# Will this change to a Trainium2 kernel pass its check?

The kernel runs 3 model parts in a row (ditl, santa, persimmon) on the 8 cores of one Trainium2 chip. It is written with Tile and Bass and kept as a source tree under src/, which a build step joins into one file. The check builds it, runs it in the instruction-level simulator with the race detector on, and compares the outputs with a reference. The source before the change passes.

## The change

~~~diff
--- a/src/common/loom.py
+++ b/src/common/loom.py
@@ -1,18 +1,31 @@
-from collections import deque
+from dataclasses import dataclass
 WARM_FROM = 2.0
+@dataclass
+class Entry:
+    scope: str
+    work: object
+    after: tuple
 class Loom:
     def __init__(self, nc, warm):
-        self.nc, self.warm, self.backlog, self.reached, self.clock = nc, warm, deque(), {}, 0.0
+        self.nc, self.warm, self.backlog, self.reached, self.clock = nc, warm, [], {}, 0.0
         self.last_copy = None
-    def later(self, scope, work):
-        self.backlog.append((scope, work))
-    def _piece(self):
-        scope, work = self.backlog[0]
-        with self.nc.named_scope(scope):
-            item = next(work, None)
+    def later(self, scope, work, after=(), low=False):
+        entry = Entry(scope, work, after)
+        at = len(self.backlog) if low else sum(not e.low for e in self.backlog)
+        entry.low = low
+        self.backlog.insert(at, entry)
+    def _due(self, entry):
+        mark, us = entry.after or (None, 0)
+        return mark is None or mark in self.reached and self.clock >= self.reached[mark] + us
+    def _piece(self, force=False):
+        entry = next((e for e in self.backlog if self._due(e)), self.backlog[0] if force and self.backlog else None)
+        if entry is None:
+            return None
+        with self.nc.named_scope(entry.scope):
+            item = next(entry.work, None)
         if item is None:
-            self.backlog.popleft()
-            self.reached[scope] = self.clock
+            self.backlog.remove(entry)
+            self.reached[entry.scope] = self.clock
             return 0.0
         if isinstance(item, str):
             self.reached[item] = self.clock
@@ -20,22 +33,27 @@
         self.clock += item
         return item
     def space(self, us):
-        while us > 0 and self.backlog:
-            us -= self._piece()
+        while us > 0 and (piece := self._piece()) is not None:
+            us -= piece
         return us
     def fill(self, us):
         us = self.space(us)
+        if us > 0:
+            self.clock += us
         if us > WARM_FROM:
             self.warm(us - WARM_FROM / 2)
-            self.clock += us
-    def run(self, work, gap):
+    def spend(self, us):
+        self.clock += us
+    def run(self, work, gap, own=False):
         for item in work:
             if item == 0:
                 self.fill(gap)
+            elif own:
+                self.spend(item)
     def until(self, mark):
         while mark not in self.reached:
             assert self.backlog, f"nothing in the backlog reaches {mark}"
-            self._piece()
+            self._piece(force=True)
     def wait(self, mark, us):
         self.until(mark)
         self.fill(us - (self.clock - self.reached[mark]))
--- a/src/program.py
+++ b/src/program.py
@@ -13,8 +13,8 @@
         self.env, arena = env, env.arena
         self.pool = stack.enter_context(env.tc.tile_pool(name="small", bufs=1))
         banks = {
-            "s1": (0, 1, 2), "s2": (3, 4, 5), "work": (4, 5), "pv": (6,), "wide": (0, 1, 2, 3), "chain": (7,),
-            "late": (4, 5, 6, 7), "values": (6, 7), "early": (5,),
+            "s1": (0, 1, 2), "s2": (3, 4, 5), "work": (4, 5), "pv": (6,), "wide": (0, 1, 2), "chain": (7,),
+            "late": (4, 5, 6, 7), "values": (6, 7), "early": (5,), "own": (6, 3), "write": (6, 7),
         }
         self.roles = {name: Banks(arena, firsts, name) for name, firsts in banks.items()}
         self.scratch = {
--- a/src/santa/run.py
+++ b/src/santa/run.py
@@ -1,3 +1,5 @@
+from itertools import chain
+from src.common.loom import braid
 from src.ditl import mlp as d_mlp
 from src.ditl.config import GROUPS as D_GROUPS
 from src.persimmon import attend as p_attend
@@ -38,23 +40,23 @@
             env.stream.wait_for(arrived)
             s_load.weight(env, "w_up")
             p_load.keys(env)
+            loom.reached["s.loads"] = loom.clock
         loom.later("s.attn", s_attend.attend(env, roles, p.pool, p.scratch["s"], load_rest))
-        for c in range(SEQS // CHUNK):
-            loom.later("p.keys", p_attend.flip_keys(env, roles["work"], c))
-        loom.later("s.up_bias", fold.up_bias(env, roles["work"], p.s_columns))
-    if name == "a":
+        p.flips = chain.from_iterable(p_attend.flip_keys(env, roles["work"], c) for c in range(SEQS // CHUNK))
+        loom.later("s.up_bias", fold.up_bias(env, roles["work"], p.s_columns), after=("s.attn", 0), low=True)
         loom.wait("s.attn.a", 7)
+        loom.later("s.o.b", s_out.project_out(env, roles["own"], p.s["b"]), after=("s.attn.b", 7))
     else:
         loom.until("s.o.b")
+        loom.until("s.up_bias")
 def output(p, name):
     env, loom, banks, g = p.env, p.env.loom, p.roles["chain"], p.s[name]
     if name == "a":
-        loom.run(s_out.project_out(env, banks, g), 0.5)
+        loom.run(s_out.project_out(env, banks, g), 0.5, own=True)
     else:
         loom.later("s.up.a", s_mlp.up(env, p.roles["wide"], p.plain, p.s["a"]))
     s_out.spread(env, banks, p.pool, p.s_columns, g)
     if name == "a":
-        loom.later("s.o.b", s_out.project_out(env, p.roles["work"], p.s["b"]))
         loom.until("s.o.b")
         return
     probe = env.nc.gpsimd.tensor_copy(env.take("s_probe")[:], env["s_h_b"][:1, 0, 0, :1])
@@ -63,16 +65,16 @@
     p_load.weights(env)
     p_load.tables(env)
 def up(p, name):
-    env, loom, late = p.env, p.env.loom, p.roles["late"]
+    env, loom, banks = p.env, p.env.loom, p.roles["write"]
     if name == "a":
-        loom.later("s.up.b", s_mlp.up(env, p.roles["wide"], p.line, p.s["b"]))
+        loom.later("s.up.b", braid(s_mlp.up(env, p.roles["wide"], p.line, p.s["b"]), p.flips, 3))
         env.fill(1)
         for i in range(2):
-            d_mlp.write(env, late, D_GROUPS[i], i)
+            d_mlp.write(env, banks, D_GROUPS[i], i)
             loom.space(8)
     else:
         loom.space(12)
-        d_mlp.write(env, late, D_GROUPS[2], 2)
+        d_mlp.write(env, banks, D_GROUPS[2], 2)
     loom.until(f"s.up.{name}")
     if name == "b":
         p_load.output_weights(env)
~~~

## Review

The diff rewrites the backlog of src/common/loom.py and src/santa/run.py newly imports braid from it, while no hunk defines braid. Does src/common/loom.py already define braid, and what do its remaining lines do with yielded items?

~~~text
$ cat -n src/common/loom.py | sed -n '1,70p'
1	from collections import deque
2	WARM_FROM = 2.0
3	class Loom:
4	    def __init__(self, nc, warm):
5	        self.nc, self.warm, self.backlog, self.reached, self.clock = nc, warm, deque(), {}, 0.0
6	        self.last_copy = None
7	    def later(self, scope, work):
8	        self.backlog.append((scope, work))
9	    def _piece(self):
10	        scope, work = self.backlog[0]
11	        with self.nc.named_scope(scope):
12	            item = next(work, None)
13	        if item is None:
14	            self.backlog.popleft()
15	            self.reached[scope] = self.clock
16	            return 0.0
17	        if isinstance(item, str):
18	            self.reached[item] = self.clock
19	            return 0.0
20	        self.clock += item
21	        return item
22	    def space(self, us):
23	        while us > 0 and self.backlog:
24	            us -= self._piece()
25	        return us
26	    def fill(self, us):
27	        us = self.space(us)
28	        if us > WARM_FROM:
29	            self.warm(us - WARM_FROM / 2)
30	            self.clock += us
31	    def run(self, work, gap):
32	        for item in work:
33	            if item == 0:
34	                self.fill(gap)
35	    def until(self, mark):
36	        while mark not in self.reached:
37	            assert self.backlog, f"nothing in the backlog reaches {mark}"
38	            self._piece()
39	    def wait(self, mark, us):
40	        self.until(mark)
41	        self.fill(us - (self.clock - self.reached[mark]))
42	def braid(main, side, every=1):
43	    for i, item in enumerate(main):
44	        yield item
45	        if i % every == every - 1:
46	            extra = next(side, None)
47	            if extra is not None:
48	                yield extra
49	    yield from side
~~~

braid does exist at src/common/loom.py:42-49, and it exhausts its side generator after its main one. The run.py hunks move flip_keys into that side. How does src/santa/run.py order attend, fold.up_bias, project_out and up?

~~~text
$ cat -n src/santa/run.py | sed -n '1,80p'
1	from src.ditl import mlp as d_mlp
2	from src.ditl.config import GROUPS as D_GROUPS
3	from src.persimmon import attend as p_attend
4	from src.persimmon import load as p_load
5	from src.persimmon import out as p_out
6	from src.persimmon import rows as p_rows
7	from src.persimmon.config import CHUNK, SEQS
8	from src.program import EXP_AND_LN
9	from src.santa import attend as s_attend
10	from src.santa import fold, project
11	from src.santa import load as s_load
12	from src.santa import mlp as s_mlp
13	from src.santa import out as s_out
14	from src.santa.config import DOWN_ORDER
15	def enter(p, name):
16	    env, loom, work, pool, s = p.env, p.env.loom, p.roles["chain"], p.pool, p.s[name]
17	    if name == "a":
18	        for tile in ("s_k", "s_v", "s_q", "s_xf"):
19	            env.take(tile)
20	        env.nc.gpsimd.memset(env["s_v"][:, :, 128:129], 1.0)
21	    d_mlp.finish(env, work, pool, p.d[name])
22	    env.fill(0.5)
23	    project.spread(env, work, pool, s)
24	    project.residual(env, p.s_columns, s)
25	    if name == "a":
26	        project.bias_diagonals(env)
27	    project.keys_and_values(env, work, s)
28	    if name == "b":
29	        loom.until("d.down.c")
30	        d_mlp.finish(env, work, pool, p.d["c"])
31	    else:
32	        loom.later("s.q.a", project.queries(env, p.roles["wide"], s))
33	def attention(p, name):
34	    env, loom, roles = p.env, p.env.loom, p.roles
35	    if name == "a":
36	        env.nc.scalar.preload_act_table_set(EXP_AND_LN)
37	        def load_rest(arrived):
38	            env.stream.wait_for(arrived)
39	            s_load.weight(env, "w_up")
40	            p_load.keys(env)
41	        loom.later("s.attn", s_attend.attend(env, roles, p.pool, p.scratch["s"], load_rest))
42	        for c in range(SEQS // CHUNK):
43	            loom.later("p.keys", p_attend.flip_keys(env, roles["work"], c))
44	        loom.later("s.up_bias", fold.up_bias(env, roles["work"], p.s_columns))
45	    if name == "a":
46	        loom.wait("s.attn.a", 7)
47	    else:
48	        loom.until("s.o.b")
49	def output(p, name):
50	    env, loom, banks, g = p.env, p.env.loom, p.roles["chain"], p.s[name]
51	    if name == "a":
52	        loom.run(s_out.project_out(env, banks, g), 0.5)
53	    else:
54	        loom.later("s.up.a", s_mlp.up(env, p.roles["wide"], p.plain, p.s["a"]))
55	    s_out.spread(env, banks, p.pool, p.s_columns, g)
56	    if name == "a":
57	        loom.later("s.o.b", s_out.project_out(env, p.roles["work"], p.s["b"]))
58	        loom.until("s.o.b")
59	        return
60	    probe = env.nc.gpsimd.tensor_copy(env.take("s_probe")[:], env["s_h_b"][:1, 0, 0, :1])
61	    env.stream.wait_for(probe.ins.name)
62	    s_load.weight(env, "w_down")
63	    p_load.weights(env)
64	    p_load.tables(env)
65	def up(p, name):
66	    env, loom, late = p.env, p.env.loom, p.roles["late"]
67	    if name == "a":
68	        loom.later("s.up.b", s_mlp.up(env, p.roles["wide"], p.line, p.s["b"]))
69	        env.fill(1)
70	        for i in range(2):
71	            d_mlp.write(env, late, D_GROUPS[i], i)
72	            loom.space(8)
73	    else:
74	        loom.space(12)
75	        d_mlp.write(env, late, D_GROUPS[2], 2)
76	    loom.until(f"s.up.{name}")
77	    if name == "b":
78	        p_load.output_weights(env)
79	def first_down(p):
80	    env, loom, wide, work = p.env, p.env.loom, p.roles["wide"], p.roles["late"]
~~~

The diff drops the mark p.keys, reorders flip_keys and changes the banks under roles. Which lines of src wait on loom marks, queue work, or take banks by role name?

~~~text
$ grep -rnE 'loom\.|p\.keys|roles\[|\.until\(|\.later\(|Banks\(|last_copy|\.reached|flips|env\.fill' src
src/ditl/mlp.py:31:    env.fill(0.5)
src/ditl/mlp.py:37:    env.fill(0.5)
src/ditl/run.py:20:    env, work = p.env, p.roles["work"]
src/ditl/run.py:34:    env, work, wide, pool = p.env, p.roles["work"], p.roles["wide"], p.pool
src/ditl/run.py:37:    p.columns_of_x, p.own_x = d_first.columns(env, wide, pool), d_first.own_columns(env, (p.roles["pv"], p.roles["chain"]))
src/ditl/run.py:49:    env, work, wide, pool, columns = p.env, p.roles["work"], p.roles["wide"], p.pool, p.d_columns
src/ditl/run.py:69:    env.loom.later("d.attn", d_attend.attend(env, p.roles, pool, p.scratch["d"]))
src/ditl/run.py:70:    env.fill(4)
src/ditl/run.py:75:        loom.wait("d.attn.a", 9)
src/ditl/run.py:77:        loom.until("d.attn.c")
src/ditl/run.py:78:        env.fill(5)
src/ditl/run.py:79:        loom.later("d.up.a", d_mlp.up(env, p.roles["wide"], p.plain, p.d["a"]))
src/ditl/run.py:81:    env, work, g = p.env, p.roles["chain" if name == "a" else "late"], OUT_GROUPS[name]
src/ditl/run.py:91:        env.loom.until("d.up.a")
src/ditl/run.py:93:    env, loom, wide, work, s_cols = p.env, p.env.loom, p.roles["wide"], p.roles["work"], p.s_columns
src/ditl/run.py:96:    loom.later("d.down.a", braid(d_mlp.down(env, wide, p.d["a"]), p.folded, 2))
src/ditl/run.py:97:    loom.later("d.up.b", d_mlp.up(env, wide, p.plain, p.d["b"]))
src/ditl/run.py:98:    loom.later("d.down.b", d_mlp.down(env, wide, p.d["b"]))
src/ditl/run.py:100:        loom.later(f"d.up.{name}", d_mlp.up(env, wide, p.line, p.d[name]))
src/ditl/run.py:101:        loom.later(f"d.down.{name}", d_mlp.down(env, wide, p.d[name]))
src/ditl/attend.py:54:    shift, units = attention.row_shift(env, roles["s2"]), []
src/ditl/attend.py:58:    fillers = [(("shift", 0), queries_or_keys(env, roles["early"], GROUPS[1], 0, False)), (("third", 0), values(env, roles["values"]))]
src/ditl/out.py:13:        env.loom.run(turn_rows(env, banks, mixed[:, :, at : at + part.own], f"d_mixed_{part.name}", rows, part.own), 0.3)
src/ditl/out.py:15:    arrived(env.loom.last_copy)
src/ditl/out.py:16:    env.fill(0.4)
src/ditl/out.py:20:        env.fill(1.2 if m + each == K else 0)
src/schedule.py:30:        yield f"d.down.{name}", lambda: loom.wait(f"d.down.{name}", 8)
src/schedule.py:40:    yield "p.out", lambda: loom.until(f"s.down.{DOWN_ORDER[-1]}")
src/schedule.py:44:    env.loom = Loom(env.nc, warmer(env, program.roles["pv"]))
src/common/norm.py:27:    env.fill(0.3)
src/common/norm.py:33:    env.fill(0.12 * k_tiles)
src/common/norm.py:35:    env.fill(0.3)
src/common/loom.py:5:        self.nc, self.warm, self.backlog, self.reached, self.clock = nc, warm, deque(), {}, 0.0
src/common/loom.py:6:        self.last_copy = None
src/common/loom.py:15:            self.reached[scope] = self.clock
src/common/loom.py:18:            self.reached[item] = self.clock
src/common/loom.py:36:        while mark not in self.reached:
src/common/loom.py:40:        self.until(mark)
src/common/loom.py:41:        self.fill(us - (self.clock - self.reached[mark]))
src/common/env.py:22:        self.loom.fill(us)
(93 lines in all)
~~~

run.py:42-48 showed p.keys as a scope queued after s.attn; the 40 listed lines stop at env.py:22, so the list is incomplete. Which lines of src/persimmon use roles, banks by name, marks, or the flip_keys product?

~~~text
$ grep -rnE 'flip_keys|p_kt|roles\[|Banks\(|loom\.(wait|until|later|run|space)|last_copy|yield' src/persimmon
src/persimmon/run.py:7:    env, work = p.env, p.roles["late"]
src/persimmon/run.py:21:    env, work, pool = p.env, p.roles["late"], p.pool
src/persimmon/attend.py:7:def flip_keys(env, banks, c):
src/persimmon/attend.py:16:    yield cost(CHUNK * BLOCKS, P)
~~~

run.py:42-43 queued flip_keys directly behind s.attn, and run.py:71-75 gives d_mlp.write a bank set that the diff changes from late to write. What does arena.py do when a tile is placed or taken?

~~~text
$ cat -n src/common/arena.py | sed -n '1,75p'
1	from dataclasses import dataclass
2	from concourse import bass, mybir
3	SBUF_BYTES = 200 * 1024
4	BANK_BYTES = 2048
5	BANKS = 8
6	ALIGN = 32
7	@dataclass(frozen=True)
8	class Region:
9	    name: str
10	    shape: tuple
11	    dtype: object
12	    first: str
13	    last: str
14	    at: int
15	    @property
16	    def bytes(self):
17	        n = mybir.dt.size(self.dtype)
18	        for extent in self.shape[1:]:
19	            n *= extent
20	        return -(-n // ALIGN) * ALIGN
21	def check_plan(regions, stages):
22	    when, placed = {s: i for i, s in enumerate(stages)}, []
23	    for r in regions:
24	        lo, hi, end = when[r.first], when[r.last], r.at + r.bytes
25	        assert lo <= hi and end <= SBUF_BYTES, r
26	        for other, a, b, x, y in placed:
27	            assert other != r.name and not (a < end and r.at < b and x <= hi and lo <= y), f"{r.name} meets {other}"
28	        placed.append((r.name, r.at, end, lo, hi))
29	class Arena:
30	    def __init__(self, tc, stack, regions, stages):
31	        self.regions = {r.name: r for r in regions}
32	        check_plan(regions, stages)
33	        self.when, self.now = {s: i for i, s in enumerate(stages)}, 0
34	        self.strays = set()
35	        self.sbuf = stack.enter_context(tc.tile_pool(name="arena", bufs=1))
36	        self.psum = stack.enter_context(tc.tile_pool(name="banks", bufs=1, space=bass.MemoryType.PSUM))
37	    def enter(self, stage):
38	        assert self.when[stage] >= self.now, f"{stage} comes too late"
39	        self.now = self.when[stage]
40	    def check(self, name):
41	        r = self.regions[name]
42	        if not self.when[r.first] <= self.now <= self.when[r.last]:
43	            stage = next(s for s, i in self.when.items() if i == self.now)
44	            self.strays.add(f"{name} lives {r.first}..{r.last}, used in {stage}")
45	    def take(self, name):
46	        self.check(name)
47	        r = self.regions[name]
48	        return self.sbuf.tile(list(r.shape), r.dtype, name=name, offset=r.at)
49	    def bank(self, first, shape, dtype, name):
50	        return self.psum.tile(shape, dtype, name=name, offset=first * BANK_BYTES)
51	class Banks:
52	    def __init__(self, arena, firsts, name):
53	        self.arena, self.firsts, self.name, self.turn = arena, firsts, name, 0
54	    def next(self, shape, dtype=mybir.dt.float32):
55	        first = self.firsts[self.turn % len(self.firsts)]
56	        self.turn += 1
57	        return self.arena.bank(first, shape, dtype, self.name)
58	class Slots:
59	    def __init__(self, arena, names):
60	        self.arena, self.names, self.turn = arena, names, 0
61	    def next(self, shape=None, dtype=None):
62	        r = self.arena.regions[self.names[self.turn % len(self.names)]]
63	        self.arena.check(r.name)
64	        self.turn += 1
65	        return self.arena.sbuf.tile(list(shape or r.shape), dtype or r.dtype, name=r.name, offset=r.at)
~~~

arena.py:49-57 showed that a role hands out banks in turn by fixed offset, and arena.py:42-44 records tiles used outside their stages. The diff gives d_mlp.write banks 6 and 7. What is held open in a bank across env.fill at src/ditl/mlp.py:31 and 37?

~~~text
$ cat -n src/ditl/mlp.py | sed -n '1,55p'
1	from src.common import exchange
2	from src.common.env import ACT
3	from src.common.flip import columns_to_rows
4	from src.common.geometry import CORES, OWN, P
5	from src.common.linear import add_blocks, features_by_tokens
6	from src.ditl import modulation
7	from src.ditl.config import K, M, OUT_GROUPS
8	def up(env, banks, line, g):
9	    env.take(f"d_hid_{g.name}")
10	    hid, w = lambda: env[f"d_hid_{g.name}"], lambda: env["d_w_up"]
11	    whole = next(x for x in OUT_GROUPS.values() if g.tiles[0] in x.tiles)
12	    at = OWN * (g.tiles[0] - whole.tiles[0])
13	    h = lambda: env[f"d_h_{whole.name}"]
14	    for m in range(M):
15	        ps, bias = banks.next([P, g.cols]), env["d_bias"]
16	        def evacuate():
17	            return env.nc.scalar.activation(hid()[:, m, :], ps[:], ACT.Gelu_apprx_tanh, bias=bias[:, 3 + m : 4 + m])
18	        pair = lambda k: (w()[:, k, m * P : (m + 1) * P], h()[:, :, k, at : at + g.own])
19	        yield from line.product(ps, K, pair, g.cols, [w(), h()], [hid(), bias], "scalar", evacuate)
20	def down(env, banks, g):
21	    env.take(f"d_part_{g.name}")
22	    weight, act = lambda k, m: env["d_w_down"][:, k, m * P : (m + 1) * P], lambda k: env[f"d_hid_{g.name}"][:, k, :]
23	    def evacuate(m, ps):
24	        copy = env.nc.scalar.copy if m % 2 else env.nc.vector.tensor_copy
25	        copy(env[f"d_part_{g.name}"][:, :, m, :], ps[:].rearrange("p (r t) -> p r t", r=CORES))
26	    yield from features_by_tokens(env, banks, weight, M, range(K), act, g.cols, evacuate)
27	    exchange.scatter_columns(env, f"d_parts_{g.name}", env[f"d_part_{g.name}"][:])
28	def finish(env, banks, pool, g):
29	    n, x, y = g.own, env["d_xf"][:, :, g.mine], env.take(f"d_y_{g.name}")
30	    ps = add_blocks(env, banks, f"d_parts_{g.name}", K * n)
31	    env.fill(0.5)
32	    modulation.add_gated(env, y[:], x, ps[:].rearrange("p (k t) -> p k t", k=K), n, 5)
33	def write(env, banks, g, i):
34	    n, y = len(g.tiles), env[f"d_y_{g.name}"]
35	    rows, every = env.take(f"d_yrows{i % 2}")[: g.own, :], f"d_every{i}"
36	    ps = columns_to_rows(env, banks, lambda c: y[:, c, :], g.own, K)
37	    env.fill(0.5)
38	    env.nc.scalar.copy(rows, ps[:])
39	    exchange.gather(env, every, rows, "R (j i) n -> S (R i) j n", j=n)
40	    out = env.outs[0][g.first : g.first + g.cols, :].rearrange("(j p) n -> p j n", p=P)
41	    env.nc.gpsimd.dma_start(out=out, in_=env[every][:])
~~~

The persimmon grep placed flip_keys at src/persimmon/attend.py:7-16 and showed no reader of a p.keys mark in that folder. The diff delays flip_keys into the s.up.b braid. Which tiles does flip_keys take, read and write, and what else in that file depends on it?

~~~text
$ cat -n src/persimmon/attend.py | sed -n '1,45p'
1	from concourse import mybir
2	from src.common.env import ACT, ALU, BF16, F32
3	from src.common.geometry import P
4	from src.common.linear import cost
5	from src.persimmon.config import BLOCKS, CHUNK, FRAME, SCALE, SEQS
6	X = mybir.AxisListType.X
7	def flip_keys(env, banks, c):
8	    nc, rows, half = env.nc, env[f"p_keys{c}"], CHUNK // 2
9	    cols = env.take(f"p_keys{c}")
10	    halves = [banks.next([P, half, BLOCKS, P], BF16) for _ in range(2)]
11	    for b in range(CHUNK):
12	        for block in range(BLOCKS):
13	            nc.tensor.transpose(halves[b // half][:, b % half, block, :], rows[:, b, block, :], env["ident"][:])
14	    nc.vector.tensor_copy(cols[:, :half, :, :], halves[0][:])
15	    nc.scalar.copy(cols[:, half:, :, :], halves[1][:])
16	    yield cost(CHUNK * BLOCKS, P)
17	def pairs_of_q(env, banks):
18	    nc, out, v_cols = env.nc, env["p_q_pairs"], env.take("p_v_cols")
19	    for block in range(BLOCKS):
20	        at = slice(block * P, (block + 1) * P)
21	        ps = banks.next([P, 2, SEQS], BF16)
22	        nc.tensor.transpose(ps[:, 0, :], env["p_qk"][:, 0, at], env["ident"][:SEQS, :SEQS])
23	        nc.tensor.transpose(ps[:, 1, :], env["p_v_rows"][:, at], env["ident"][:SEQS, :SEQS])
24	        for h in range(2):
25	            rows = slice(64 * h, 64 * h + 64)
26	            nc.vector.tensor_copy(out[rows, block, h, :SEQS], ps[rows, 0, :])
27	        nc.vector.tensor_copy(v_cols[:, block, :], ps[:, 1, :])
28	def scores(env, banks, pool):
29	    nc, q, out = env.nc, env["p_q_pairs"], env["p_s_cols"]
30	    ps = banks.next([P, BLOCKS, 2, FRAME])
31	    for b in range(SEQS):
32	        for block in range(BLOCKS):
33	            keys = env[f"p_keys{b // CHUNK}"][:, b % CHUNK, block, :]
34	            nc.tensor.matmul(ps[:, block, :, b], lhsT=keys, rhs=q[:, block, :, b], start=True, stop=True)
35	    env.fill(0.4)
36	    nc.vector.tensor_copy(out[:, :, :, :SEQS], ps[:, :, :, :SEQS])
37	    prod = pool.tile([SEQS, 4, 64], F32, name="p_prod")
38	    qkv = env["p_qk"]
39	    nc.vector.tensor_mul(prod[:].rearrange("f h e -> f (h e)"), qkv[:, 0, :], qkv[:, 1, :])
40	    rows = pool.tile([SEQS, 4], F32, name="p_new_rows")
41	    nc.vector.tensor_reduce(rows[:], prod[:], axis=X, op=ALU.add)
42	    new = env["p_s_new"]
43	    for h in range(2):
44	        nc.vector.tensor_copy(new[64 * h : 64 * h + SEQS, :], rows[:].rearrange("f (c h) -> f h c", h=2)[:, h, :])
45	def softmax(env, banks, pool):
~~~

The wide grep pointed to src/schedule.py:30-44 for the stage order and the warmer on the pv role. Since flip_keys moves between stages, which stages run in what order, and where are the strays of arena.py:44 judged?

~~~text
$ cat -n src/schedule.py | sed -n '1,70p'
1	from concourse import mybir
2	from src.common import consts
3	from src.common.loom import Loom
4	from src.common.warm import warmer
5	from src.ditl import run as ditl
6	from src.ditl.plan import regions as d_regions
7	from src.persimmon import run as persimmon
8	from src.persimmon.plan import regions as p_regions
9	from src.program import Program
10	from src.santa import run as santa
11	from src.santa.config import DOWN_ORDER
12	from src.santa.plan import regions as s_regions
13	ORDERED = {getattr(mybir.EngineType, name) for name in ("PE", "Activation", "DVE", "Pool", "SP")}
14	STAGES = (
15	    "start", "d.mod", "d.attn.a", "d.out.a", "d.attn.b", "d.out.b", "d.attn.c", "d.out.c", "d.down.a", "d.fin.a", "d.down.b",
16	    "d.fin.b", "s.attn.a", "s.out.a", "s.attn.b", "s.out.b", "s.up.a", "s.up.b", "s.down.5", "p.qkv", "p.attn", "p.out", "s.down.2", "end",
17	)
18	def regions():
19	    return consts.regions() + d_regions() + s_regions() + p_regions()
20	def steps(p):
21	    loom = p.env.loom
22	    yield "start", lambda: ditl.load_first(p)
23	    yield "start", lambda: ditl.first_norm(p)
24	    yield "d.mod", lambda: ditl.modulate(p)
25	    for name, group in (("a", "a"), ("c", "bc")):
26	        yield f"d.attn.{name}", lambda: ditl.attention(p, name)
27	        yield f"d.out.{name}", lambda: ditl.output(p, group)
28	    yield "d.down.a", lambda: ditl.plan_mlp(p)
29	    for name in "ab":
30	        yield f"d.down.{name}", lambda: loom.wait(f"d.down.{name}", 8)
31	        yield f"d.fin.{name}", lambda: santa.enter(p, name)
32	    for name in "ab":
33	        yield f"s.attn.{name}", lambda: santa.attention(p, name)
34	        yield f"s.out.{name}", lambda: santa.output(p, name)
35	    for name in "ab":
36	        yield f"s.up.{name}", lambda: santa.up(p, name)
37	    yield "s.down.5", lambda: santa.first_down(p)
38	    yield "p.qkv", lambda: persimmon.rows(p)
39	    yield "p.attn", lambda: persimmon.attention(p)
40	    yield "p.out", lambda: loom.until(f"s.down.{DOWN_ORDER[-1]}")
41	    yield "s.down.2", lambda: santa.last_down(p)
42	def run(env, stack):
43	    program = Program(env, stack)
44	    env.loom = Loom(env.nc, warmer(env, program.roles["pv"]))
45	    with env.tc.manual_schedule(engines=ORDERED):
46	        for stage, step in steps(program):
47	            env.arena.enter(stage)
48	            with env.nc.named_scope(stage):
49	                step()
50	    assert not env.arena.strays, "\n".join(sorted(env.arena.strays))
~~~

mlp.py:36-38 holds one bank tile across env.fill(0.5); flip_keys rewrites p_keys and schedule.py:14-50 judges strays. Open hazards: width of the write tile in bank 7, line.product on three wide banks, project_out b meeting spread a. Where in src/common are bank tiles, product and their counts set?

~~~text
$ grep -rnE '\.next\(|^class |def product|def columns_to_rows|def features_by_tokens|def warmer|semaphore|wait_ge|wait_op|then_inc|firsts|% [0-9a-z]|deps|critical|last_copy =' src/common
src/common/flip.py:4:    ps = banks.next([P, blocks, n], BF16)
src/common/flip.py:8:def columns_to_rows(env, banks, cols, n, blocks):
src/common/flip.py:9:    ps = banks.next([n, blocks * P], BF16)
src/common/pace.py:12:class Pace:
src/common/norm.py:20:    ps = banks.next([P, n])
src/common/line.py:3:class Line:
src/common/line.py:6:        self.filled = [env.tc.alloc_semaphore(f"{name}_filled{i}") for i in range(RING)]
src/common/line.py:7:        self.emptied = {e: [env.tc.alloc_semaphore(f"{name}_{e}{i}") for i in range(RING)] for e in ("scalar", "vector")}
src/common/line.py:8:    def product(self, ps, n, pair, columns, reads, writes, engine, evacuate):
src/common/line.py:13:        with env.tc.tile_critical(name=self.name, done=done) as self.section:
src/common/line.py:17:            last.then_inc(filled, 1)
src/common/line.py:18:            getattr(env.nc, engine).wait_ge(filled, 1)
src/common/line.py:19:            evacuate().then_inc(emptied, 1)
src/common/line.py:21:class Plain:
src/common/line.py:24:    def product(self, ps, n, pair, columns, reads, writes, engine, evacuate):
src/common/warm.py:3:def warmer(env, banks):
src/common/warm.py:5:        ps = banks.next([P, P])
src/common/arena.py:8:class Region:
src/common/arena.py:29:class Arena:
src/common/arena.py:51:class Banks:
src/common/arena.py:52:    def __init__(self, arena, firsts, name):
src/common/arena.py:53:        self.arena, self.firsts, self.name, self.turn = arena, firsts, name, 0
src/common/arena.py:55:        first = self.firsts[self.turn % len(self.firsts)]
src/common/arena.py:58:class Slots:
src/common/arena.py:62:        r = self.arena.regions[self.names[self.turn % len(self.names)]]
src/common/loom.py:3:class Loom:
src/common/loom.py:6:        self.last_copy = None
src/common/loom.py:45:        if i % every == every - 1:
src/common/geometry.py:6:class Group:
src/common/stream.py:3:class Stream:
src/common/stream.py:6:        self.sems = [env.tc.alloc_semaphore(f"load{i}") for i in range(DEPTH)]
src/common/stream.py:12:        with env.tc.tile_critical(name=f"load{self.turn}", done={(sem, 16 * len(parts)): [tile[:]]}) as section:
src/common/stream.py:14:                (engine or env.nc.sync).dma_start(out=out, in_=source).then_inc(sem, 16)
src/common/columns.py:3:class Columns:
src/common/columns.py:17:        ps = banks.next([P, self.rows], BF16)
src/common/env.py:8:class Env:
src/common/linear.py:21:def features_by_tokens(env, banks, weight, k_tiles, m_tiles, act, cols, evacuate):
src/common/linear.py:23:        ps = banks.next([P, cols])
src/common/linear.py:27:    ps = banks.next([P, m_tiles, n])
src/common/linear.py:35:    ps, recv = banks.next([P, n]), env[name][:].rearrange("p r k t -> p r (k t)")
(52 lines in all)
~~~

flip.py:9 shows the write tile is BF16 of blocks times P columns, so its width in bank 7 rests on K. line.py:6-19 shows a ring of semaphores inside critical sections. What is RING, and what orders reuse of a bank when wide has three?

~~~text
$ cat -n src/common/line.py | sed -n '1,40p'
1	from src.common.linear import accumulating, cost
2	RING = 4
3	class Line:
4	    def __init__(self, env, name):
5	        self.env, self.name, self.turn = env, name, 0
6	        self.filled = [env.tc.alloc_semaphore(f"{name}_filled{i}") for i in range(RING)]
7	        self.emptied = {e: [env.tc.alloc_semaphore(f"{name}_{e}{i}") for i in range(RING)] for e in ("scalar", "vector")}
8	    def product(self, ps, n, pair, columns, reads, writes, engine, evacuate):
9	        env = self.env
10	        filled, emptied = self.filled[self.turn % RING], self.emptied[engine][self.turn % RING]
11	        self.turn += 1
12	        done = {(filled, 1): [ps[:], *(t[:] for t in reads)], (emptied, 1): [ps[:], *(t[:] for t in writes)]}
13	        with env.tc.tile_critical(name=self.name, done=done) as self.section:
14	            for i in range(n):
15	                lhsT, rhs = pair(i)
16	                last = env.nc.tensor.matmul(ps[:], lhsT=lhsT, rhs=rhs, start=i == 0, stop=i == n - 1)
17	            last.then_inc(filled, 1)
18	            getattr(env.nc, engine).wait_ge(filled, 1)
19	            evacuate().then_inc(emptied, 1)
20	        yield cost(n, columns)
21	class Plain:
22	    def __init__(self, env):
23	        self.env = env
24	    def product(self, ps, n, pair, columns, reads, writes, engine, evacuate):
25	        yield from accumulating(self.env, ps[:], n, pair, columns)
26	        evacuate()
~~~

line.py:2-19 gives RING four and repeated waits for count one; with three banks product n+3 takes the bank of n before n+4 takes its semaphores. stream.py:6-14 also rings semaphores, and flip_keys now follows the loads of run.py:62-64. When may stream.py reuse the semaphore of a p_keys load?

~~~text
$ cat -n src/common/stream.py | sed -n '1,40p'
1	from concourse import mybir
2	DEPTH = 12
3	class Stream:
4	    def __init__(self, env):
5	        self.env, self.turn, self.gate = env, 0, None
6	        self.sems = [env.tc.alloc_semaphore(f"load{i}") for i in range(DEPTH)]
7	    def wait_for(self, name):
8	        self.gate = name
9	    def load(self, tile, *parts, engine=None):
10	        env, sem = self.env, self.sems[self.turn % DEPTH]
11	        self.turn += 1
12	        with env.tc.tile_critical(name=f"load{self.turn}", done={(sem, 16 * len(parts)): [tile[:]]}) as section:
13	            for out, source in parts:
14	                (engine or env.nc.sync).dma_start(out=out, in_=source).then_inc(sem, 16)
15	        if self.gate is not None:
16	            wait = mybir.DependencyInfo(mybir.DependencyClass.Sync, mybir.DependencyReason.DATA)
17	            env.tc.add_manual_dep(section, self.gate, wait, reason="a load held back for an exchange")
18	            self.gate = None
19	    def columns(self, tile, source, width=512):
20	        width = min(width, tile.shape[2])
21	        cuts = range(0, tile.shape[2], width)
22	        self.load(tile, *((tile[:, :, c : c + width], source[:, :, c : c + width]) for c in cuts))
~~~

stream.py:10 takes the 12 semaphores in turn, and stream.py itself writes no wait on the earlier reader; the gate is the one dependency that it adds by hand. flip_keys now follows run.py:62-64. How many loads do p_load.keys, weights and tables make, and what are SEQS, CHUNK and BLOCKS?

~~~text
$ grep -rnE 'stream|load\(|^def (keys|weights|tables|output_weights)|^    for .*:$|^[A-Z][A-Z_, 0-9]* = |p_keys' src/persimmon
src/persimmon/config.py:1:WIDTH = 2048
src/persimmon/config.py:2:K = WIDTH // 128
src/persimmon/config.py:3:SEQS = 48
src/persimmon/config.py:4:HEADS = 4
src/persimmon/config.py:5:BLOCKS = 2
src/persimmon/config.py:6:OWN = HEADS * 64
src/persimmon/config.py:7:FRAME = 64
src/persimmon/config.py:8:EPS = 1e-5
src/persimmon/config.py:9:SCALE = 0.125
src/persimmon/config.py:10:TURNED = 16
src/persimmon/config.py:11:CHUNK = 6
src/persimmon/config.py:12:COLUMNS = (("persimmon_g_a", 16), ("persimmon_b_a", 16), ("persimmon_b_o", 2))
src/persimmon/config.py:13:SHARDS = {
src/persimmon/rows.py:8:QK = 2 * HEADS
src/persimmon/rows.py:17:    env.stream.wait_for(copy.ins.name)
src/persimmon/rows.py:24:    for lo, hi in ((0, 2), (2, 3)):
src/persimmon/rows.py:51:    for part, x, y in zip(parts, (lo, hi, hi, lo), (cos, sin, cos, sin)):
src/persimmon/plan.py:4:TABLE = (
src/persimmon/plan.py:7:    ("p_keys0", (P, 6, 2, 128), BF16, "s.attn.a", "p.attn", 195936),
src/persimmon/plan.py:8:    ("p_keys1", (P, 6, 2, 128), BF16, "s.attn.a", "p.attn", 73728),
src/persimmon/plan.py:9:    ("p_keys2", (P, 6, 2, 128), BF16, "s.attn.a", "p.attn", 182176),
src/persimmon/plan.py:10:    ("p_keys3", (P, 6, 2, 128), BF16, "s.attn.a", "p.attn", 185696),
src/persimmon/plan.py:11:    ("p_keys4", (P, 6, 2, 128), BF16, "s.attn.a", "p.attn", 188768),
src/persimmon/plan.py:12:    ("p_keys5", (P, 6, 2, 128), BF16, "s.attn.a", "p.attn", 154272),
src/persimmon/plan.py:13:    ("p_keys6", (P, 6, 2, 128), BF16, "s.attn.a", "p.attn", 85504),
src/persimmon/plan.py:14:    ("p_keys7", (P, 6, 2, 128), BF16, "s.attn.a", "p.attn", 200832),
src/persimmon/attend.py:6:X = mybir.AxisListType.X
src/persimmon/attend.py:7:def flip_keys(env, banks, c):
src/persimmon/attend.py:8:    nc, rows, half = env.nc, env[f"p_keys{c}"], CHUNK // 2
src/persimmon/attend.py:9:    cols = env.take(f"p_keys{c}")
src/persimmon/attend.py:11:    for b in range(CHUNK):
src/persimmon/attend.py:19:    for block in range(BLOCKS):
src/persimmon/attend.py:31:    for b in range(SEQS):
src/persimmon/attend.py:33:            keys = env[f"p_keys{b // CHUNK}"][:, b % CHUNK, block, :]
src/persimmon/attend.py:43:    for h in range(2):
src/persimmon/attend.py:49:    for block in range(BLOCKS):
src/persimmon/attend.py:58:    for block in range(BLOCKS):
src/persimmon/attend.py:65:    for block in range(BLOCKS):
src/persimmon/attend.py:69:    for block in range(BLOCKS):
src/persimmon/attend.py:77:    for block in range(BLOCKS):
(57 lines in all)
~~~

The last grep showed eight p_keys tiles, each living s.attn.a to p.attn (plan.py:7-14), with SEQS 48, CHUNK 6 and BLOCKS 2; it did not show the load counts of p_load.keys, weights and tables. The stage hazard of flip_keys closes on read lines; the width of write's tile in bank 7 and the reuse of stream semaphores stay open. Does the check on the changed kernel pass?

## Verdict

1. The change moves flip_keys from behind s.attn into the s.up.b braid, queues project_out b before spread a, cuts wide to banks 0-2 and gives write banks 6 and 7.
2. Before, the backlog was first in, first out (loom.py:9-20). Now s.attn stays ahead while it is unfinished, so project_out b takes banks 6 and 3 after attention; run.py adds until("s.up_bias") before s.up.a.
3. Write holds ps across env.fill(0.5) (mlp.py:36-38), where flips may now run. Flips use work, banks 4 and 5; write uses 6 and 7, so neither takes the other's slot. The warmer needs more than 2 us (loom.py:28), so that fill cannot open pv bank 6. The width of ps in bank 7 rests on the K of ditl, which was not read.
4. p_keys tiles live s.attn.a to p.attn (plan.py:7-14), so take in s.up.b is no stray. until("s.up.b") exhausts the braid before p.attn reads the columns.
5. Line: with three banks, product n+3 reuses the bank of n before n+4 reuses its semaphores (line.py:10-19), which orders them at least as strictly as four banks.
6. Open: stream.py:10 reuses a semaphore every 12 loads, and flips now follow the loads of run.py:62-64. Their count was not read. This risk weighs most; likely it does not fire.

Forecast: passes.

## The check

~~~text
tile_stack_ditl_santa_persimmon.py: 45 modules, 1991 lines
Relative error of output 0 in the simulator: 2.257e-03
Relative error of output 1 in the simulator: 4.509e-03
Relative error of output 2 in the simulator: 5.110e-03
1 passed
~~~

## What the pass rests on

The kernel passed, with output errors up to 5.110e-03, so the open reuse of stream semaphores did not fire. The separation of write from flip_keys by banks comes into play if a flip falls inside the fill of mlp.py:37. What does s_mlp.up yield in the braid?

~~~text
$ cat -n src/santa/mlp.py | sed -n '1,40p'
1	from src.common import exchange
2	from src.common.env import ACT
3	from src.common.flip import columns_to_rows
4	from src.common.geometry import CORES, OWN, P, in_token_order, token_order
5	from src.common.linear import accumulating, add_blocks
6	from src.santa.config import DOWN_ORDER, GROUPS, K, M
7	def _part(j):
8	    return f"s_part_{DOWN_ORDER.index(j) % 2}"
9	def up(env, banks, line, g):
10	    env.take(f"s_hid_{g.name}")
11	    hid, h, w, n = lambda: env[f"s_hid_{g.name}"], lambda: env[f"s_h_{g.name}"], lambda: env["s_w_up"], len(g.tiles)
12	    for m in range(M):
13	        ps, bias = banks.next([P, g.cols]), env["s_up_bias"]
14	        def evacuate():
15	            out = token_order(hid()[:, m, :], n)
16	            return env.nc.scalar.activation(out, in_token_order(ps[:], n), ACT.Gelu_apprx_tanh, bias=bias[:, m : m + 1])
17	        pair = lambda k: (w()[:, k, m * P : (m + 1) * P], h()[:, :, k, :])
18	        yield from line.product(ps, K, pair, g.cols, [w(), h()], [hid(), bias], "scalar", evacuate)
19	def down(env, banks, j):
20	    g, at = GROUPS[j // 3], (j % 3) * P
21	    env.take(_part(j))
22	    for m in range(0, K, 4):
23	        ps = banks.next([P, 4, P])
24	        for i in range(4):
25	            col = (m + i) * P
26	            pair = lambda k: (env["s_w_down"][:, k, col : col + P], env[f"s_hid_{g.name}"][:, k, at : at + P])
27	            yield from accumulating(env, ps[:, i, :], M, pair, P)
28	        out = env[_part(j)][:, :, m : m + 4, :].rearrange("p r m i -> p m r i")
29	        copy = env.nc.scalar.copy if m % 8 else env.nc.vector.tensor_copy
30	        copy(out, ps[:].rearrange("p m (r i) -> p m r i", r=CORES))
31	    exchange.scatter_columns(env, f"s_parts_{j}", env[_part(j)][:])
32	def finish(env, banks, j):
33	    at = slice(OWN * j, OWN * j + OWN)
34	    x, y = env["s_xf"][:, :, at], env["s_y"][:, :, at]
35	    ps = add_blocks(env, banks, f"s_parts_{j}", K * OWN)
36	    env.fill(0.3)
37	    env.nc.vector.tensor_add(y, ps[:].rearrange("p (k t) -> p k t", k=K), x)
38	def write(env, banks, i, first, n):
39	    own, y = n * OWN, env["s_y"][:, :, OWN * first : OWN * (first + n)]
40	    rows, every = env.take(f"s_yrows{i}")[:own, :], f"s_every_{first}"
~~~

Whether flip_keys runs inside the fill of mlp.py:37 depends on the costs that s.up.a, attend.py:16 and line.py:20 yield. How does src/common/linear.py compute cost, and what does accumulating yield for the plain line of s.up.a?

~~~text
$ cat -n src/common/linear.py | sed -n '1,45p'
1	from src.common import exchange
2	from src.common.geometry import CORES, P
3	COLUMN = 1 / 1950
4	LEAST = 0.026
5	GRAIN = 0.5
6	def cost(matmuls, columns):
7	    return matmuls * max(LEAST, columns * COLUMN + 0.002)
8	def accumulate(env, ps, pairs):
9	    for _ in accumulating(env, ps, len(pairs), lambda i: pairs[i], 0):
10	        pass
11	def accumulating(env, ps, n, pair, columns):
12	    traced = 0.0
13	    for i in range(n):
14	        lhsT, rhs = pair(i)
15	        env.nc.tensor.matmul(ps, lhsT=lhsT, rhs=rhs, start=i == 0, stop=i == n - 1)
16	        traced += cost(1, columns)
17	        if traced >= GRAIN and i < n - 1:
18	            yield traced
19	            traced = 0.0
20	    yield traced
21	def features_by_tokens(env, banks, weight, k_tiles, m_tiles, act, cols, evacuate):
22	    for m in m_tiles:
23	        ps = banks.next([P, cols])
24	        yield from accumulating(env, ps[:], k_tiles, lambda k: (weight(k, m), act(k)), cols)
25	        evacuate(m, ps)
26	def few_tokens(env, banks, weight, k_tiles, m_tiles, act, n, arrivals=None):
27	    ps = banks.next([P, m_tiles, n])
28	    for m in range(m_tiles):
29	        for k in range(k_tiles):
30	            product = env.nc.tensor.matmul(ps[:, m, :], lhsT=weight(k, m), rhs=act(k), start=k == 0, stop=k == k_tiles - 1)
31	            if arrivals:
32	                exchange.read(env, arrivals, product)
33	    return ps
34	def add_blocks(env, banks, name, n):
35	    ps, recv = banks.next([P, n]), env[name][:].rearrange("p r k t -> p r (k t)")
36	    for r in range(CORES):
37	        product = env.nc.tensor.matmul(ps[:], lhsT=env["ident"][:], rhs=recv[:, r, :], start=r == 0, stop=r == CORES - 1)
38	        exchange.read(env, name, product)
39	    return ps
~~~

The check passed with 12 stream semaphores although flip_keys follows the loads of run.py. The number of loads between a p_keys load and its flip was never read. Which lines of src/persimmon/load.py issue loads for keys, weights, tables and output_weights?

~~~text
$ grep -rnE . src/persimmon/load.py
1:import numpy as np
2:from src.common import consts
3:from src.common.env import BF16
4:from src.common.geometry import P
5:from src.persimmon.config import CHUNK, FRAME, SEQS
6:def _cache(env, name, c):
7:    source = env.ins[f"persimmon_{name}"].rearrange("b h s e -> s b h e")
8:    return source[:, CHUNK * c : CHUNK * (c + 1), :, :]
9:def keys(env):
10:    for c in range(SEQS // CHUNK):
11:        tile = env.take(f"p_keys{c}")
12:        env.stream.load(tile, (tile[:].rearrange("s b c (h e) -> s b (c h) e", h=2), _cache(env, "k_past", c)))
13:def values(env):
14:    tile = env.take("p_v_past")
15:    env.stream.load(tile, *((tile[:, CHUNK * c : CHUNK * (c + 1), :, :], _cache(env, "v_past", c)) for c in range(SEQS // CHUNK)))
16:def weights(env):
17:    nc, ins, by_k = env.nc, env.ins, lambda x: env.ins[f"persimmon_w_{x}"].rearrange("(k p) c -> p k c", p=P)
18:    w, b = env.take("p_w_qkv"), env.take("p_b_qkv")
19:    env.stream.load(w, *((w[:, :, i, :], by_k(x)) for i, x in enumerate("qkv")))
20:    for i, x in enumerate("qkv"):
21:        nc.sync.dma_start(out=b[:, i, :], in_=ins[f"persimmon_b_{x}"][:].partition_broadcast(SEQS))
22:    turn, gains = env.take("p_turn"), env.take("p_gains")
23:    for i, (x, g) in enumerate((("cos", "g_qn"), ("sin", "g_kn"))):
24:        nc.sync.dma_start(out=turn[:, i, :], in_=ins[f"persimmon_{x}"][0, :].partition_broadcast(SEQS))
25:        nc.sync.dma_start(out=gains[:, i, :], in_=ins[f"persimmon_{g}"][:].partition_broadcast(SEQS))
26:def output_weights(env):
27:    env.stream.columns(env.take("p_w_o"), env.ins["persimmon_w_o"].rearrange("(k p) c -> p k c", p=P))
28:def tables(env):
29:    pair, row = np.arange(P)[:, None], np.arange(FRAME)[None, :]
30:    consts.load_table(env, "p_pick_row", pair % FRAME == row, BF16)
31:    consts.load_table(env, "p_pick_head", pair // FRAME == np.arange(P)[None, :] // 64, BF16)
32:def zeros(env):
33:    for name in ("p_q_pairs", "p_s_cols", "p_s_new"):
34:        env.nc.vector.memset(env.take(name)[:], 0)
~~~

With the line of run.py:68, mlp.py:12-18 yields one item per product, and load.py:9-12 makes eight key loads, so DEPTH 12 leaves room for w_down and w_qkv. The six later flips lean on braid finishing its side generator before s.up.b is reached. Does the kernel fail when the braid receives two flips instead of eight?

The change drops the p.keys queue entry, so loom.until("s.up.b") in src/santa/run.py now guards flip_keys: braid ends with its side generator (loom.py, yield from side), which makes all eight chunks turn before scores reads p_keys at attend.py:33. Cutting the side to two chunks removes that completeness alone and leaves d.down.a's braid as it is. Chunks 2 to 7 then keep rows as loaded. The shapes fit and the loads are still awaited, so scores should contract over the wrong axis without any race, and output 2 should miss the reference.

~~~diff
--- a/src/santa/run.py
+++ b/src/santa/run.py
@@ -1,4 +1,4 @@
-from itertools import chain
+from itertools import chain, islice
 from src.common.loom import braid
 from src.ditl import mlp as d_mlp
 from src.ditl.config import GROUPS as D_GROUPS
@@ -67,7 +67,7 @@
 def up(p, name):
     env, loom, banks = p.env, p.env.loom, p.roles["write"]
     if name == "a":
-        loom.later("s.up.b", braid(s_mlp.up(env, p.roles["wide"], p.line, p.s["b"]), p.flips, 3))
+        loom.later("s.up.b", braid(s_mlp.up(env, p.roles["wide"], p.line, p.s["b"]), islice(p.flips, 2), 3))
         env.fill(1)
         for i in range(2):
             d_mlp.write(env, banks, D_GROUPS[i], i)
~~~

Wrong values are likely: the build and the run should finish with no race reported, outputs 0 and 1 should stay near 2e-03 and 5e-03, and output 2, likely Persimmon's, should exceed the tolerance because six key chunks are never transposed.

~~~text
tile_stack_ditl_santa_persimmon.py: 45 modules, 1991 lines
Relative error of output 0 in the simulator: 2.257e-03
Relative error of output 1 in the simulator: 4.509e-03
Relative error of output 2 in the simulator: 2.771e-01
E   AssertionError: relative error 2.770594e-01 > 2e-2 in output 2
E   assert 0.2770593900228304 < 0.02
1 failed
~~~

## Why

In src/santa/run.py the change no longer queues flip_keys by itself; the eight chunks ride as the side of the braid queued as s.up.b. In src/common/loom.py braid ends with yield from side, and s.up.b is marked as reached when its generator is exhausted, so loom.until("s.up.b") returns with all eight p_keys tiles turned, before the p.attn stage. The changed kernel passed. With the side cut to two chunks by islice, outputs 0 and 1 kept their errors, while output 2 rose from 5.110e-03 to 2.771e-01, over the limit of 2e-2. The runs do not isolate the bank choices, the ring of 12 load semaphores or the moved project_out. In these versions output 2 held where all eight key chunks were turned before scores read them, and failed where six stayed as loaded.

Read before the verdict: src/common/loom.py:1-70, src/santa/run.py:1-80, src/common/arena.py:1-75, src/ditl/mlp.py:1-55, src/persimmon/attend.py:1-45, src/schedule.py:1-70, src/common/line.py:1-40, src/common/stream.py:1-40.
